# Will this change to a Trainium2 kernel pass its check?

The kernel runs 3 model parts in a row (sdxl, openelm, qwen317) on the 8 cores of one Trainium2 chip. It is written with Tile and Bass and kept as a source tree under src/, which a build step joins into one file. The check builds it, runs it in the instruction-level simulator with the race detector on, and compares the outputs with a reference. The source before the change passes.

## The change

~~~diff
--- a/src/common/fold.py
+++ b/src/common/fold.py
@@ -48,11 +48,20 @@
     a = act.did(act.eng.activation(r, r, Act.Exp, scale=-0.5))
     if put:
         put()
-    dve.wait(dve, dve.did(dve.eng.scalar_tensor_tensor(out=halves(xg[:]), in0=pair[:, :, 0:320], scalar=tot[:, 0:1], in1=halves(gain), op0=Alu.subtract, op1=Alu.mult)))
-    beat(s, dve, stage)
+    def centre(c):
+        for b in range(2):
+            lo, hi = max(c.start, 320 * b), min(c.stop, 320 * b + 320)
+            if lo < hi:
+                n = dve.did(dve.eng.scalar_tensor_tensor(out=xg[:, lo:hi], in0=pair[:, b, lo - 320 * b:hi - 320 * b], scalar=tot[:, 0:1], in1=gain[:, lo:hi], op0=Alu.subtract, op1=Alu.mult))
+        return n
+    pieces, counts = [slice(128 * a, 128 * b) for a, b in cuts], []
+    centred = centre(pieces[0])
     dve.wait(act, a)
-    pieces = [slice(128 * a, 128 * b) for a, b in cuts]
-    return [dve.did(dve.eng.scalar_tensor_tensor(out=xn[:, c], in0=xg[:, c], scalar=r, in1=bias[:, c], op0=Alu.mult, op1=Alu.add)) for c in pieces]
+    for c, after in zip(pieces, pieces[1:] + [None]):
+        dve.wait(dve, centred)
+        counts.append(dve.did(dve.eng.scalar_tensor_tensor(out=xn[:, c], in0=xg[:, c], scalar=r, in1=bias[:, c], op0=Alu.mult, op1=Alu.add)))
+        centred = centre(after) if after else None
+    return counts
 def turn(s, xn, ready, cuts, outs, banks):
     pe, done = s.pe, []
     for (a, b), bank, n, lane, out in zip(cuts, banks, ready, (s.act, s.dve, s.act), outs):
--- a/src/common/outputs.py
+++ b/src/common/outputs.py
@@ -5,10 +5,9 @@
 def others(k, i, own):
     half = lambda ap, c: ap.rearrange("(h n) (c f) -> c n h f", h=2, c=2)[c, own:]
     return [(half(k.outs[i], c), half(k.received[i], c)) for c in range(2)]
-def store(k, rows, last=False):
-    queues = (k.sp, k.act) if last else (k.sp,)
-    for rank, _ in arms(k, mybir.EngineType.SP, *[mybir.EngineType.Activation] * last):
+def store(k, rows):
+    for rank, _ in arms(k, mybir.EngineType.SP):
         if not rank:
-            for i, (out, src) in enumerate(rows):
-                queues[i % len(queues)].dma_start(out=out, in_=src)
+            for out, src in rows:
+                k.sp.dma_start(out=out, in_=src)
 
--- a/src/openelm/ffn.py
+++ b/src/openelm/ffn.py
@@ -35,13 +35,15 @@
     t = k.t
     with section(k, "openelm_ffn") as s:
         s.act.eng.preload_act_table(Act.Silu)
-        warm(s, 4, "e_ffn")
+        warm(s, 7, "e_ffn")
         s.dve.did(s.dve.eng.memset(t["e_hid"][64:128, len(ROWS) - 1, :], 0.0))
         banks = Banks(s, "e_ffn")
         ready = up(s, banks)
         partial_sums(s, banks, lambda a, m: t["e_hid"][:, a, 128 * m:128 * m + 128], lambda a: t["e_wdn"][:, a, :], range(len(ROWS)), ready,
                      pieces(t), (s.act, s.dve, s.act))
         rows_of_qwen.start(s)
+        s.pe.wait(*banks.free[t.uses["e_ffn"]["late"][0]])
+        warm(s, 3, "e_ffn", "late")
         s.finished(s.pe, "ident", "identf", "resid", "e_hRa", "e_hRb", "e_wg", "e_wu", "e_wdn", "e_hid")
         s.finished(s.act, "e_sil", *k.pair)
         s.finished(s.dve, "e_sil", "e_hid", *k.pair)
--- a/src/openelm/plan.py
+++ b/src/openelm/plan.py
@@ -4,7 +4,7 @@
              ("kv_turned", (1,), ("small",)), ("q_turned", (2,), ("turned",))],
     "e_attn": [("scores", (0, 1, 2), ()), ("spare", (5,), ()), ("turned", (3, 4, 5), ("spare",)), ("values", (6,), ()), ("sums", (7,), ()),
                ("mixed", (6, 0, 3), ("values", "scores", "turned")), ("small", (1,), ("scores",)), ("rows_turned", (2,), ("scores",))],
-    "e_ffn": [("picked", (7,), ()), ("spare", (6,), ()), ("ring", tuple(range(7)), ("spare",))],
+    "e_ffn": [("picked", (7,), ()), ("spare", (6,), ()), ("ring", tuple(range(7)), ("spare",)), ("late", (0,), ("ring",))],
 }
 REGIONS = [
     ("e_wq", 25600, [128, 12, 768], BF16, "s_ag", "e_in"),
--- a/src/qwen317/ffn.py
+++ b/src/qwen317/ffn.py
@@ -117,5 +117,5 @@
         s.finished(pe, k.pair[2], t["pickQ"], t["resid"], t["ident"], t["sumQ"], t["q_rsR"])
 def store_out(k):
     out = k.outs[2].rearrange("(r t) (q f) -> (t q) r f", r=8, q=4)
-    store(k, [(out[32 * i:32 * i + 32], k.t["y2R"][32 * i:32 * i + 32]) for i in range(2)], last=True)
+    store(k, [(out, k.t["y2R"][:])])
 
--- a/src/sdxl/cross.py
+++ b/src/sdxl/cross.py
@@ -109,11 +109,10 @@
         n = project(s, pair, mix, w, range(BLOCKS, 2 * BLOCKS), banks=(b,))[0]
         s.ready(lane, lane.take(pe, n, t[f"coS{b}"][:], pair[:, b, 0:320]), t[f"coS{b}"])
     send(0, act)
+    send(1, dve)
     g.turn(1, normed)
     put[1] = g.put(1, dve)
-    own = [g.mix(0, put[0], act)]
-    send(1, dve)
-    own.append(g.mix(1, put[1], act))
+    own = [g.mix(0, put[0], act), g.mix(1, put[1], act)]
     for each, part in zip(own, (range(0, 3), range(3, 5))):
         pe.wait(*each)
         project(s, t.pair_of("cross", "next"), mix, w, part, first=False, last=False)
--- a/src/sdxl/ln1.py
+++ b/src/sdxl/ln1.py
@@ -9,10 +9,20 @@
         n = dve.did(dve.eng.bn_stats(out=bn[:, i, :], in_=x[:, 320 * i:320 * i + 320]))
     dve.wait(dve, n)
     return dve.did(dve.eng.bn_aggr(out=st[:, 0:2], in_=bn))
-def rstd(s, st, n):
+def sums(s, x, junk, st):
+    act = s.act
+    act.did(act.eng.activation(junk[0], x, Act.Copy, accum_out=st[:, 0:1]))
+    return act.did(act.eng.activation(junk[1], x, Act.Square, accum_out=st[:, 1:2]))
+def moments(s, n, sums, st):
+    dve = s.dve
+    dve.wait(s.act, n)
+    dve.wait(dve, dve.did(dve.eng.tensor_scalar(out=sums, in0=sums, scalar1=1.0 / 1280, scalar2=None, op0=Alu.mult)))
+    dve.did(dve.eng.tensor_copy(st[:, 0:1], sums[:, 0:1]))
+    return dve.did(dve.eng.scalar_tensor_tensor(out=st[:, 1:2], in0=sums[:, 0:1], scalar=sums[:, 0:1], in1=sums[:, 1:2], op0=Alu.mult, op1=Alu.subtract))
+def rstd(s, st, n, sign):
     act, r = s.act, st[:, 2:3]
     act.wait(s.dve, n)
-    act.wait(act, act.did(act.eng.activation(r, st[:, 1:2], Act.Ln, bias=s.k.eps[EPS])))
+    act.wait(act, act.did(act.eng.activation(r, st[:, 1:2], Act.Ln, scale=sign, bias=s.k.eps[EPS])))
     return act.did(act.eng.activation(r, r, Act.Exp, scale=-0.5))
 def turn(s, normed):
     k, t, pe, act, dve = s.k, s.k.t, s.pe, s.act, s.dve
@@ -40,8 +50,10 @@
     s.act.eng.preload_act_table_set("natural_log_exp_and_others")
     copy = turn_vectors(s, 0, t.bank("ln1", "vectors"))
     warm(s, 11, "ln1", cut=2)
-    found = [rstd(s, st[:, 4 * j:4 * j + 4], stats(s, t[f"x{j}"], st[:, 4 * j:4 * j + 4], st[:, 8 + 24 * j:32 + 24 * j].rearrange("p (a b) -> p a b", b=6)))
-             for j in range(2)]
+    junk = [t["hT"][:, a:a + 5, :].rearrange("p k n -> p (k n)") for a in (0, 5)]
+    summed = sums(s, t["x1"][:, :], junk, st[:, 32:34])
+    found = [rstd(s, st[:, 0:4], stats(s, t["x0"], st[:, 0:4], st[:, 8:32].rearrange("p (a b) -> p a b", b=6)), 1.0)]
+    found.append(rstd(s, st[:, 4:8], moments(s, summed, st[:, 32:34], st[:, 4:8]), -1.0))
     normed = []
     for j in range(2):
         dve.wait(s.act, found[j])
~~~

## Review

The diff adds a second warm in src/openelm/ffn.py on a bank named late and a wait on banks.free. Lines 1 to 60 of that file are read first: what stands ahead of the new wait on the tensor engine, and which banks does the section use?

~~~text
$ cat -n src/openelm/ffn.py | sed -n '1,60p'
1	from src.common.banks import Banks
2	from src.common.exchange import around, pieces_to_owners
3	from src.common.kernel import Act
4	from src.common.matmul import gated, partial_sums
5	from src.common.order import section
6	from src.common.warm import warm
7	from src.openelm.config import KT, ROWS, SENT, TOKENS
8	from src.qwen317 import rows as rows_of_qwen
9	def up(s, banks):
10	    t, last, first = s.k.t, len(ROWS) - 1, SENT[0]
11	    pieces_ = [t[f"e_hR{c}"][:].rearrange("p r (i m t) -> p i m r t", i=n, m=2) for c, n in zip("ab", SENT)]
12	    h = [piece[:, i] for piece, n in zip(pieces_, SENT) for i in range(n)]
13	    inside = [[(0, w, 128 * a)] for a in range(last) for w in ("e_wg", "e_wu")] + [[(0, "e_wg", 384), (64, "e_wu", 384)]]
14	    taken = [banks.take() for _ in inside]
15	    def product(b, steps):
16	        n = 128 // len(inside[b])
17	        for i in steps:
18	            for p, w, col in inside[b]:
19	                inst = s.pe.eng.matmul(taken[b][1][p:p + n, 0:TOKENS], t[w][:, 3 * (i % 4) + i // 4, col:col + n], h[i],
20	                                       start=i == 0, stop=i == KT - 1)
21	        return s.pe.did(inst) if steps[-1] == KT - 1 else None
22	    for b in range(len(inside)):
23	        product(b, range(first))
24	    done, rest = {-2: 0, -1: 0}, range(first, KT)
25	    for a in range(last):
26	        gate, up_ = ((taken[b][0], taken[b][1][:, 0:TOKENS], product(b, rest)) for b in (2 * a, 2 * a + 1))
27	        done[a] = gated(s, banks, gate, up_, t["e_sil"][:, a % 2, :], done[a - 2], t["e_hid"][:, a, :], Act.Silu)
28	    (q, ps), n = taken[-1], product(len(inside) - 1, rest)
29	    done[last] = gated(s, banks, (q, ps[0:64, 0:TOKENS], n), (q, ps[64:128, 0:TOKENS], n), t["e_sil"][64:128, last % 2, :], done[last - 2],
30	                       t["e_hid"][0:64, last, :], Act.Silu)
31	    return {a: (s.dve, done[a]) for a in range(last + 1)}
32	def pieces(t):
33	    return [(0, 0, t["e_rsS0"]), (1, 0, t["e_rsS1a"]), (1, 768, t["e_rsS1b"])]
34	def run(k):
35	    t = k.t
36	    with section(k, "openelm_ffn") as s:
37	        s.act.eng.preload_act_table(Act.Silu)
38	        warm(s, 4, "e_ffn")
39	        s.dve.did(s.dve.eng.memset(t["e_hid"][64:128, len(ROWS) - 1, :], 0.0))
40	        banks = Banks(s, "e_ffn")
41	        ready = up(s, banks)
42	        partial_sums(s, banks, lambda a, m: t["e_hid"][:, a, 128 * m:128 * m + 128], lambda a: t["e_wdn"][:, a, :], range(len(ROWS)), ready,
43	                     pieces(t), (s.act, s.dve, s.act))
44	        rows_of_qwen.start(s)
45	        s.finished(s.pe, "ident", "identf", "resid", "e_hRa", "e_hRb", "e_wg", "e_wu", "e_wdn", "e_hid")
46	        s.finished(s.act, "e_sil", *k.pair)
47	        s.finished(s.dve, "e_sil", "e_hid", *k.pair)
48	def rows(k):
49	    return [(k.t["e_hR" + x][:], k.t["e_hS" + x][:].rearrange("p k n -> p (k n)")) for x in "ab"]
50	def exchange(k, output):
51	    t = k.t
52	    return around(k, pieces_to_owners([(t["e_rsRa"], [(0, t["e_rsS0"])]), (t["e_rsRb"], [(0, t["e_rsS1a"]), (768, t["e_rsS1b"])])]), stream="sums",
53	                  output=output, delay=5)
54	def total(s):
55	    t, pe = s.k.t, s.pe
56	    p = t.bank("q_intake", "sums")[:, 0:384]
57	    pe.eng.matmul(p, t["identf"][:, :], t["resid"][:, 0:384], start=True, stop=False)
58	    for m, name in enumerate(("e_rsRa", "e_rsRb")):
59	        for q in range(4):
60	            inst = pe.eng.matmul(p[32 * q:32 * q + 32, :], t["sumE"][:, m].rearrange("p e t -> p (e t)"), t[name][:, 384 * q:384 * q + 384], start=False, stop=m == 1)
~~~

The tensor engine runs up and partial_sums before the new wait, over a ring of banks. The file imports Banks from src/common/banks.py: what does banks.free hold, and how does take move through the ring?

~~~text
$ cat -n src/common/banks.py | sed -n '1,40p'
1	class Banks:
2	    def __init__(self, s, stage):
3	        order = s.k.t.uses[stage]["ring"]
4	        self.s, self.order, self.i, self.free = s, list(order), 0, {}
5	    def take(self):
6	        q = self.order[self.i % len(self.order)]
7	        self.i += 1
8	        if q in self.free:
9	            self.s.pe.wait(*self.free[q])
10	        return q, self.s.k.pair[q // 2][:, q % 2, :]
11	    def read(self, q, lane, n):
12	        self.free[q] = (lane, n)
13	        return lane, n
~~~

The same file imports partial_sums and gated from src/common/matmul.py: which banks do they take, and which reader frees each one and when?

~~~text
$ cat -n src/common/matmul.py | sed -n '1,60p'
1	from src.common.kernel import Alu
2	def accumulate(s, ps, lhs, rhs, steps, first=True, last=True, ready=None):
3	    steps = list(steps)
4	    for i in steps:
5	        if ready:
6	            s.pe.wait(*ready[i])
7	        inst = s.pe.eng.matmul(ps, lhs(i), rhs(i), start=first and i == steps[0], stop=last and i == steps[-1])
8	    return s.pe.did(inst) if last else None
9	def gated(s, banks, gate, up, tmp, free, out, func, gate_bias=None, up_bias=None):
10	    act, dve, (gq, gp, g), (uq, up_, u) = s.act, s.dve, gate, up
11	    act.wait(s.pe, g)
12	    act.wait(dve, free)
13	    a = act.did(act.eng.activation(tmp, gp, func, **({} if gate_bias is None else dict(bias=gate_bias))))
14	    dve.wait(s.pe, u)
15	    dve.wait(act, a)
16	    if up_bias is None:
17	        n = dve.did(dve.eng.tensor_tensor(out=out, in0=up_, in1=tmp, op=Alu.mult))
18	    else:
19	        n = dve.did(dve.eng.scalar_tensor_tensor(out=out, in0=up_, scalar=up_bias, in1=tmp, op0=Alu.add, op1=Alu.mult))
20	    if banks:
21	        banks.read(gq, act, a)
22	        banks.read(uq, dve, n)
23	    return n
24	def partial_sums(s, banks, lhs, w, steps, ready, pieces, lanes):
25	    for m, c0, out in pieces:
26	        used = {}
27	        for n, a in enumerate(range(0, out.shape[-1], 512)):
28	            width = min(512, out.shape[-1] - a)
29	            q, ps = banks.take()
30	            c = accumulate(s, ps[:, 0:width], lambda i: lhs(i, m), lambda i: w(i)[:, c0 + a:c0 + a + width], steps, ready=ready)
31	            lane = lanes[n % len(lanes)]
32	            used[lane.name] = banks.read(q, lane, lane.take(s.pe, c, out[:, a:a + width], ps[:, 0:width]))
33	        for lane, c in used.values():
34	            s.ready(lane, c, out)
~~~

The diff passes a fourth argument, late, to warm, which is imported from src/common/warm.py: what does that argument select, and what does warm write?

~~~text
$ cat -n src/common/warm.py | sed -n '1,40p'
1	def warm(s, n, stage, use="spare", cut=1):
2	    ident, width = s.k.t["ident"], 4 // cut
3	    moving = ident[:, :].unsqueeze(1).broadcast_to([128, width, 128])
4	    bank = s.k.t.bank(stage, use)[:, 0:128 * width]
5	    for _ in range(n * cut):
6	        s.pe.eng.matmul(bank, ident[:, :], moving, start=True, stop=True)
7	def beat(s, lane, stage, n=1, use="spare"):
8	    s.pe.wait(lane)
9	    warm(s, n, stage, use)
10	def paced(s, n, stage, use="spare"):
11	    t, act, before = s.k.t, s.act, [0, 0]
12	    for i in range(n):
13	        act.wait(act, before.pop(0))
14	        before.append(act.n + 1)
15	        act.did(act.eng.copy(t["pace"][:, 256 * (i % 2):256 * (i % 2) + 256], t["epsc"][0:1, 0:1].broadcast_to([1, 256])))
16	        beat(s, act, stage, use=use)
17	    s.finished(act, "pace", "epsc")
~~~

Banks.take waits for the lane recorded in free, take moves through the ring, read records a bank's reader in free, and warm writes up to 512 columns of t.bank(stage, use) with no wait of its own. The diff next rewrites centring in src/common/fold.py: which banks are pair, and who writes banks after the first returned count?

~~~text
$ cat -n src/common/fold.py | sed -n '1,80p'
1	from src.common.arena import BF16
2	from src.common.kernel import Act, Alu
3	from src.common.warm import beat, warm
4	def halves(ap):
5	    return ap.rearrange("p (a n) -> p a n", a=2)
6	def start_from(s, pair, resid, ident, bias):
7	    for b in range(2):
8	        s.pe.eng.matmul(pair[:, b, 0:320], ident[:, :], resid[:, 320 * b:320 * b + 320], start=True, stop=False)
9	    add_row(s, pair, bias)
10	def add_row(s, pair, row, alone=False):
11	    t = s.k.t
12	    for b in range(2):
13	        inst = s.pe.eng.matmul(pair[:, b, 0:320], t["lanes7"][:, row, :], t["rows7"][:, 320 * b:320 * b + 320], start=alone, stop=alone)
14	    return s.pe.did(inst)
15	def project(s, pair, lhs, w, steps, first=True, last=True, banks=range(2)):
16	    pe, counts = s.pe, []
17	    for b in banks:
18	        for i in steps:
19	            for c in range(2):
20	                col = 640 * c + 320 * b
21	                inst = pe.eng.matmul(pair[64 * c:64 * c + 64, b, 0:320], lhs(i), w(i)[:, col:col + 320],
22	                                     start=first and i == steps[0], stop=last and i == steps[-1])
23	        counts.append(pe.did(inst))
24	    return counts
25	def layer_norm(s, pair, n, gain, bias, xg, xn, cuts, st, small, stage, eps, ahead=None, beside=None):
26	    k, pe, act, dve = s.k, s.pe, s.act, s.dve
27	    bn, mom, tot = st[:, 0:12].rearrange("p (a b) -> p a b", b=6), st[:, 12:14], st[:, 14:18]
28	    ahead() if ahead else warm(s, 2, stage)
29	    for b in range(2):
30	        dve.wait(pe, n[b])
31	        m = dve.did(dve.eng.bn_stats(out=bn[:, b, :], in_=pair[:, b, 0:320]))
32	        beat(s, dve, stage, 1 + (ahead is not None and b))
33	    dve.wait(dve, m)
34	    dve.wait(dve, dve.did(dve.eng.bn_aggr(out=mom, in_=bn)))
35	    m = dve.did(dve.eng.scalar_tensor_tensor(out=mom[:, 1:2], in0=mom[:, 0:1], scalar=mom[:, 0:1], in1=mom[:, 1:2], op0=Alu.mult, op1=Alu.add))
36	    pe.wait(dve, m)
37	    m = pe.did(pe.eng.matmul(small[:, 0:2], k.t["pair2"][:, :], mom, start=True, stop=True))
38	    put = beside() if beside else None
39	    warm(s, 2, stage)
40	    dve.wait(pe, m)
41	    dve.wait(dve, dve.did(dve.eng.tensor_copy(tot[:, 0:2], small[:, 0:2])))
42	    beat(s, dve, stage, 2)
43	    m = dve.did(dve.eng.scalar_tensor_tensor(out=tot[:, 2:3], in0=tot[:, 0:1], scalar=tot[:, 0:1], in1=tot[:, 1:2], op0=Alu.mult, op1=Alu.subtract))
44	    beat(s, dve, stage)
45	    act.wait(dve, m)
46	    r = tot[:, 3:4]
47	    act.wait(act, act.did(act.eng.activation(r, tot[:, 2:3], Act.Ln, scale=-1.0, bias=k.eps[eps])))
48	    a = act.did(act.eng.activation(r, r, Act.Exp, scale=-0.5))
49	    if put:
50	        put()
51	    dve.wait(dve, dve.did(dve.eng.scalar_tensor_tensor(out=halves(xg[:]), in0=pair[:, :, 0:320], scalar=tot[:, 0:1], in1=halves(gain), op0=Alu.subtract, op1=Alu.mult)))
52	    beat(s, dve, stage)
53	    dve.wait(act, a)
54	    pieces = [slice(128 * a, 128 * b) for a, b in cuts]
55	    return [dve.did(dve.eng.scalar_tensor_tensor(out=xn[:, c], in0=xg[:, c], scalar=r, in1=bias[:, c], op0=Alu.mult, op1=Alu.add)) for c in pieces]
56	def turn(s, xn, ready, cuts, outs, banks):
57	    pe, done = s.pe, []
58	    for (a, b), bank, n, lane, out in zip(cuts, banks, ready, (s.act, s.dve, s.act), outs):
59	        ps = bank.bitcast(BF16)[:, 0:128 * (b - a)].rearrange("p (j n) -> p j n", j=b - a)
60	        pe.wait(*n)
61	        for j in range(a, b):
62	            inst = pe.eng.transpose(ps[:, j - a, :], xn[:, 128 * j:128 * j + 128], s.k.t["ident"][:, :])
63	        done.append((lane, lane.take(pe, pe.did(inst), out, ps.rearrange("p j (c n) -> p j c n", c=2))))
64	    return done
~~~

From the cross.py hunk in the diff: send(1, dve) moves ahead of g.turn and of g.mix(0). What do send, g.put and g.mix wait for, and which banks and tiles do they share?

~~~text
$ cat -n src/sdxl/cross.py | sed -n '48,127p'
48	        self.at[g] = s.pe.did(inst)
49	    def maxima(self, g):
50	        self.found[g] = minus_max(self.s, self.at[g], self.ps[g], self.nmax[:, self.blocks(g)])
51	    def exponentials(self, g):
52	        cols, n = self.blocks(g), GROUPS[g][2]
53	        self.exps[g] = exponentials(self.s, self.found[g], [self.ps[g][:, b, :] for b in range(n)], self.cells("cP", g), self.nmax[:, cols], self.tot[:, cols])
54	    def normalize(self, g):
55	        cols = self.blocks(g)
56	        return self.s.dve, divide(self.s, self.exps[g], self.cells("cP", g), self.tot[:, cols], self.inv[:, cols])
57	    def turn(self, g, ready):
58	        s, n = self.s, GROUPS[g][2]
59	        s.pe.wait(*ready)
60	        self.ps[g] = s.k.t.bank("cross", "turned", g).bitcast(BF16).rearrange("p (b n) -> p b n", b=8)[:, 0:n, :]
61	        for b, cell in enumerate(self.cells("cP", g)):
62	            inst = s.pe.eng.transpose(self.ps[g][:, b, :], cell, s.k.t["ident"][:, :])
63	        self.at[g] = s.pe.did(inst)
64	    def put(self, g, lane):
65	        return lane, lane.take(self.s.pe, self.at[g], self.s.k.t["cPT"][:, self.blocks(g), :], self.ps[g])
66	    def mix(self, g, ready, lane):
67	        s, t, (_, first, n), bank = self.s, self.s.k.t, GROUPS[g], g % 2
68	        s.pe.wait(*ready)
69	        if bank in self.mixed:
70	            s.pe.wait(*self.mixed[bank])
71	        mp = t.bank("cross", "mixed", g).rearrange("p (b n) -> p b n", b=8)
72	        for b, cell in enumerate(self.cells("cPT", g)):
73	            for p in range(2):
74	                col = 128 * (first + b) + 64 * p
75	                inst = s.pe.eng.matmul(mp[64 * p:64 * p + 64, b, :], t["cvH"][:, col:col + 64], cell[:, 64 * p:64 * p + 64], start=True, stop=True)
76	        self.mixed[bank] = lane, lane.take(s.pe, s.pe.did(inst), t["cmT"][:, self.blocks(g), :], mp[:, 0:n, :])
77	        return self.mixed[bank]
78	def attend(s):
79	    t, pe, act, dve, g = s.k.t, s.pe, s.act, s.dve, Groups(s)
80	    q = [g.queries(0, act), g.queries(1, dve)]
81	    s.ready(pe, pe.n, t["h2Sa"], t["h2Sb"])
82	    g.scores(0, q[0])
83	    g.maxima(0)
84	    g.exponentials(0)
85	    for i in (2, 3):
86	        pe.wait(*q[i - 2])
87	        q.append(g.queries(i, dve))
88	    s.ready(pe, pe.n, t["s_wcq"])
89	    for i in (2, 3, 1):
90	        g.scores(i, q[i])
91	    warm(s, 5, "cross")
92	    for i in (2, 3):
93	        g.maxima(i)
94	        g.exponentials(i)
95	    g.turn(0, g.normalize(0))
96	    warm(s, 3, "cross")
97	    g.maxima(1)
98	    g.exponentials(1)
99	    for i in (2, 3):
100	        g.turn(i, g.normalize(i))
101	    put = {2: g.put(2, dve), 3: g.put(3, act)}
102	    theirs = g.mix(2, put[2], dve), g.mix(3, put[3], act)
103	    put[0] = g.put(0, act)
104	    normed = g.normalize(1)
105	    pair, mix, w = t.pair_of("cross", "theirs"), (lambda i: t["cmT"][:, i, :]), (lambda i: t["s_wco"][:, i % BLOCKS, :])
106	    for each in theirs:
107	        pe.wait(*each)
108	    def send(b, lane):
109	        n = project(s, pair, mix, w, range(BLOCKS, 2 * BLOCKS), banks=(b,))[0]
110	        s.ready(lane, lane.take(pe, n, t[f"coS{b}"][:], pair[:, b, 0:320]), t[f"coS{b}"])
111	    send(0, act)
112	    g.turn(1, normed)
113	    put[1] = g.put(1, dve)
114	    own = [g.mix(0, put[0], act)]
115	    send(1, dve)
116	    own.append(g.mix(1, put[1], act))
117	    for each, part in zip(own, (range(0, 3), range(3, 5))):
118	        pe.wait(*each)
119	        project(s, t.pair_of("cross", "next"), mix, w, part, first=False, last=False)
120	def run(k):
121	    t, others = k.t, (k.pair[0], k.pair[1], k.pair[3])
122	    with section(k, "cross") as s:
123	        s.early(s.act, t["cqT"][:, 0, 0:1], t["cP"][:, 0, 0:1], t["stc"][:, 10:11], t["c_xn"][:, 0:1])
124	        s.early(s.dve, t["cqT"][:, 3, 0:1], t["stc"][:, 0:1], t["c_xn"][:, 1:2])
125	        attend(s)
126	        s.finished(s.pe, "h2Ra", "h2Rb", "ckT", "cqT", "cP", "cPT", "cmT", "cvH", "s_wco", "ident", *k.pair)
127	        s.seal(s.act, s.dve)
~~~

From the ln1.py hunk in the diff: the scalar engine now writes junk into hT and sums into st columns 32 to 34. What waits order those writes with later writers and readers of hT, st, x0 and x1?

~~~text
$ cat -n src/sdxl/ln1.py | sed -n '1,75p'
1	from src.common.arena import BF16
2	from src.common.consts import turn_vectors, vec
3	from src.common.kernel import Act, Alu
4	from src.common.warm import warm
5	from src.sdxl.config import EPS
6	def stats(s, x, st, bn):
7	    dve = s.dve
8	    for i in range(4):
9	        n = dve.did(dve.eng.bn_stats(out=bn[:, i, :], in_=x[:, 320 * i:320 * i + 320]))
10	    dve.wait(dve, n)
11	    return dve.did(dve.eng.bn_aggr(out=st[:, 0:2], in_=bn))
12	def rstd(s, st, n):
13	    act, r = s.act, st[:, 2:3]
14	    act.wait(s.dve, n)
15	    act.wait(act, act.did(act.eng.activation(r, st[:, 1:2], Act.Ln, bias=s.k.eps[EPS])))
16	    return act.did(act.eng.activation(r, r, Act.Exp, scale=-0.5))
17	def turn(s, normed):
18	    k, t, pe, act, dve = s.k, s.k.t, s.pe, s.act, s.dve
19	    banks = t.banks("ln1", "turned")
20	    views = [b.bitcast(BF16).rearrange("p (k n) -> p k n", k=4) for b in banks]
21	    turned, ready = {}, {}
22	    for j in range(2):
23	        pe.wait(dve, normed[j])
24	        for kk in range(10):
25	            inst = pe.eng.transpose(views[kk // 4][:, kk % 4, 128 * j:128 * j + 128], t[f"xn{j}"][:, 256 * (kk // 2) + kk % 2:256 * (kk // 2) + 256:2], t["ident"][:, :])
26	            if kk % 4 == 3 or kk == 9:
27	                turned[kk // 4] = pe.did(inst)
28	    for kk in range(10):
29	        out, src = t["hT"][:, kk, :], views[kk // 4][:, kk % 4, :]
30	        g, b = (vec(k, name, 5 * (kk % 2) + kk // 2) for name in ("sdxl_g_a", "sdxl_b_a"))
31	        if kk < 4:
32	            act.wait(pe, turned[kk // 4])
33	            ready[kk] = act, act.did(act.eng.activation(out, src, Act.Identity, bias=b, scale=g))
34	        else:
35	            dve.wait(pe, turned[kk // 4])
36	            ready[kk] = dve, dve.did(dve.eng.tensor_scalar(out=out, in0=src, scalar1=g, scalar2=b, op0=Alu.mult, op1=Alu.add))
37	    return {kk: ready[kk] for kk in (4, 0, 5, 6, 1, 7, 2, 8, 3, 9)}
38	def run(s):
39	    t, st, dve = s.k.t, s.k.t["st1"], s.dve
40	    s.act.eng.preload_act_table_set("natural_log_exp_and_others")
41	    copy = turn_vectors(s, 0, t.bank("ln1", "vectors"))
42	    warm(s, 11, "ln1", cut=2)
43	    found = [rstd(s, st[:, 4 * j:4 * j + 4], stats(s, t[f"x{j}"], st[:, 4 * j:4 * j + 4], st[:, 8 + 24 * j:32 + 24 * j].rearrange("p (a b) -> p a b", b=6)))
44	             for j in range(2)]
45	    normed = []
46	    for j in range(2):
47	        dve.wait(s.act, found[j])
48	        normed.append(dve.did(dve.eng.tensor_scalar(out=t[f"xn{j}"][:, :], in0=t[f"x{j}"][:, :], scalar1=st[:, 4 * j:4 * j + 1],
49	                                                    scalar2=st[:, 4 * j + 2:4 * j + 3], op0=Alu.subtract, op1=Alu.mult)))
50	    copied = copy()
51	    dve.wait(dve, copied)
52	    s.act.wait(dve, copied)
53	    return turn(s, normed)
~~~

Three hazards stand out: in cross, send(1) loses mix(0)'s wait on put[0]; in fold, counts[0] precedes later reads of pair; in e_ffn, the late warm may overwrite something rows_of_qwen.start put in bank 0. Ln1 junk and the store queue remain. Which banks do the plans give these stages?

~~~text
$ grep -rnE '"(theirs|turned|mixed|next|late|vectors|ring|sums|normed|small)", \(|"(cross|q_intake|ln1|ln2|ln3|e_ffn|attn|self|q_in)": \[|def start\(|(^|[^a-z_])layer_norm\(|def (bank|pair_of|banks)\(|"(hT|st1|xg|c_xg|y2R|e_hid)",|store\(k' src
src/sdxl/rows.py:8:    n = layer_norm(s, sums, n, t["norm4"][:, 2 * i, :], t["norm4"][:, 2 * i + 1, :], t["xg"], xn, cuts, t["stl"], t.bank("rows", "small"), "rows", EPS, **shadow)
src/sdxl/rows.py:48:        s.finished(s.dve, "norm4", "xg", "stl", "c_xn", *k.pair[0:3])
src/sdxl/rows.py:62:        s.finished(s.dve, "resid", "norm4", "xg", "stl", "f_xn", "cmT", *k.pair[1:3])
src/sdxl/plan.py:3:    "ln1": [("turned", (0, 1, 2), ()), ("vectors", (7,), ()), ("spare", (6,), ())],
src/sdxl/plan.py:5:    "attn": [("scores", (0, 1), ()), ("turned", (2, 3), ()), ("mixed", (4, 4, 4), ()), ("spare", (7,), ()), ("product", (6,), ()),
src/sdxl/plan.py:7:    "rows": [("sums", (0, 1), ()), ("spread", (2, 3, 4, 5), ()), ("small", (2,), ("spread",)),
src/sdxl/plan.py:8:             ("keys_turned", (7,), ()), ("turned", (3, 2, 7), ("spread", "small", "keys_turned")), ("next", (4, 5), ("spread",)), ("spare", (6,), ())],
src/sdxl/plan.py:9:    "cross": [("next", (4, 5), ()), ("queries", (6, 7, 6, 7), ()), ("scores", (0, 1, 2, 3), ()), ("spare", (7,), ("queries",)),
src/sdxl/plan.py:10:              ("turned", (0, 1, 2, 3), ("scores",)), ("mixed", (6, 7, 6, 7), ("queries", "spare")), ("theirs", (2, 3), ("turned",))],
src/sdxl/plan.py:11:    "ffn": [("spare", (7,), ()), ("vectors", (6,), ()), ("ring", tuple(range(8)), ("spare", "vectors"))],
src/sdxl/plan.py:30:    ("xg", 105472, [128, 640], F32, "s_rows", "s_rows"),
src/sdxl/plan.py:38:    ("st1", 132608, [128, 64], F32, "s_self", "s_self"),
src/sdxl/plan.py:40:    ("hT", 177152, [128, 10, 256], BF16, "s_self", "s_self"),
src/sdxl/qkv.py:48:        s.finished(s.pe, "s_wq", "s_wk", "s_wv", "hT", "xn0", "xn1", "ident", "vstage0", "mem")
src/sdxl/qkv.py:49:        s.finished(act, "hT", "st1", "vecs0", "epsc", "memT")
src/sdxl/qkv.py:50:        s.finished(dve, "hT", "st1", "vecs0", "x0", "x1", "xn0", "xn1")
src/qwen317/intake.py:33:    store(k, hand_over.rows_out(k) + own + others(k, 1, 16))
src/qwen317/rows.py:6:def start(s):
src/qwen317/plan.py:3:    "q_intake": [("sums", (0,), ()), ("small", (3,), ()), ("turned", (4,), ()), ("spare", (5,), ())],
src/qwen317/plan.py:4:    "q_ffn": [("gated", (0, 1, 2, 3), ()), ("turned", (4, 5), ()), ("spare", (7,), ()), ("down", (6, 7, 0, 1), ("gated", "spare"))],
src/qwen317/plan.py:5:    "q_sum": [("sums", (2, 3), ()), ("spare", (4,), ())],
src/qwen317/plan.py:14:    ("y2R", 53248, [64, 8, 512], BF16, "q_ffn", "end"),
src/qwen317/ffn.py:120:    store(k, [(out[32 * i:32 * i + 32], k.t["y2R"][32 * i:32 * i + 32]) for i in range(2)], last=True)
src/common/outputs.py:8:def store(k, rows, last=False):
src/common/arena.py:19:    def banks(self, stage, use):
src/common/arena.py:21:    def bank(self, stage, use, i=0):
src/common/arena.py:23:    def pair_of(self, stage, use, i=0):
src/common/order.py:7:    def start(self):
src/common/fold.py:25:def layer_norm(s, pair, n, gain, bias, xg, xn, cuts, st, small, stage, eps, ahead=None, beside=None):
src/openelm/attn.py:60:def start(s):
src/openelm/plan.py:3:    "e_in": [("picked", (0,), ()), ("small", (1,), ()), ("turned", (2,), ()), ("spare", (3,), ()), ("products", (4, 5), ()), ("sums", (6, 7), ()),
src/openelm/plan.py:5:    "e_attn": [("scores", (0, 1, 2), ()), ("spare", (5,), ()), ("turned", (3, 4, 5), ("spare",)), ("values", (6,), ()), ("sums", (7,), ()),
src/openelm/plan.py:6:               ("mixed", (6, 0, 3), ("values", "scores", "turned")), ("small", (1,), ("scores",)), ("rows_turned", (2,), ("scores",))],
src/openelm/plan.py:7:    "e_ffn": [("picked", (7,), ()), ("spare", (6,), ()), ("ring", tuple(range(7)), ("spare",))],
src/openelm/plan.py:45:    ("e_hid", 190208, [128, 4, 256], BF16, "e_ffn", "e_ffn"),
src/openelm/ffn.py:47:        s.finished(s.dve, "e_sil", "e_hid", *k.pair)
~~~

The e_ffn run calls rows_of_qwen.start(s), imported from src/qwen317/rows.py, just before the new wait and warm. Does start leave anything on the tensor engine or in a PSUM bank that the warm on bank 0 can overwrite?

~~~text
$ cat -n src/qwen317/rows.py | sed -n '1,50p'
1	from src.common.quarter import Picked
2	PIECES = [(0, 0, 0, 0, 384), (0, 384, 1, 0, 128), (1, 0, 1, 128, 256), (1, 256, 2, 0, 256),
3	          (2, 0, 2, 256, 128), (2, 128, 3, 0, 384), (3, 0, 0, 0, 384), (3, 384, 1, 0, 128)]
4	def picked(s):
5	    return Picked(s, s.k.t.bank("e_ffn", "picked"), PIECES)
6	def start(s):
7	    t = s.k.t
8	    picked(s).add(lambda q: t["identf"][:, 32 * q:32 * q + 32], lambda q, f: t["resid"][:, f], first=True)
9	def finish(s):
10	    t, p = s.k.t, picked(s)
11	    return p.ps, p.add(lambda q: t["sumE"][:, 0].rearrange("p e t -> p (e t)"), lambda q, f: t["e_rsRa"][:, 384 * q + f.start:384 * q + f.stop], last=True)
~~~

start fills the picked bank, 7, so the late warm on bank 0 spares it; theirs are banks 2 and 3, whose turned groups put[2] and put[3] were awaited through theirs before send(0). Open: what does finished in src/common/order.py do for k.pair?

~~~text
$ cat -n src/common/order.py | sed -n '1,80p'
1	from contextlib import contextmanager
2	from concourse import mybir
3	class Lane:
4	    def __init__(self, name, eng, sem):
5	        self.name, self.eng, self.sem = name, eng, sem
6	        self.start()
7	    def start(self):
8	        self.n, self.seen = 0, {}
9	    def did(self, inst):
10	        inst.then_inc(self.sem, 1)
11	        self.n += 1
12	        return self.n
13	    def wait(self, lane, n=None):
14	        n = lane.n if n is None else n
15	        if self.seen.get(lane.name, 0) < n:
16	            self.eng.wait_ge(lane.sem, n)
17	            self.seen[lane.name] = n
18	    def copy(self, out, src, scale=None):
19	        if self.name == "act":
20	            return self.did(self.eng.copy(out, src) if scale is None else self.eng.activation(out, src, mybir.ActivationFunctionType.Copy, scale=scale))
21	        if scale is None:
22	            return self.did(self.eng.tensor_copy(out, src))
23	        return self.did(self.eng.tensor_scalar(out=out, in0=src, scalar1=scale, scalar2=None, op0=mybir.AluOpType.mult))
24	    def take(self, pe, n, out, src, scale=None):
25	        self.wait(pe, n)
26	        return self.copy(out, src, scale)
27	class Section:
28	    def __init__(self, k, done):
29	        self.k, self.done, self.last, self.sealed = k, done, [], []
30	        self.pe, self.act, self.dve, self.pool = (k.lanes[n] for n in ("pe", "act", "dve", "pool"))
31	        for lane in k.lanes.values():
32	            lane.start()
33	    def ready(self, lane, n, *tensors):
34	        self.done.setdefault((lane.sem, n), []).extend(t[:] for t in tensors)
35	    def finished(self, lane, *tensors):
36	        self.last.append((lane, [self.k.t[t] if isinstance(t, str) else t for t in tensors]))
37	    def early(self, lane, *parts):
38	        for part in parts:
39	            if lane.name == "act":
40	                lane.did(lane.eng.copy(part, self.k.t["epsc"][0:part.shape[0], 0:1]))
41	            else:
42	                lane.did(lane.eng.memset(part, 0.0))
43	        lane.wait(lane)
44	    def touch(self, bank, *tensors):
45	        for t in tensors:
46	            col = self.k.t[t][:, 0, 0:1]
47	            self.pe.eng.matmul(bank[0:1, 0:1], col, col, start=True, stop=True)
48	    def seal(self, *lanes):
49	        self.sealed += lanes
50	    def close(self):
51	        for lane in self.sealed:
52	            mark = self.k.t["seal_" + lane.name]
53	            lane.did(lane.eng.copy(mark[:], self.k.t["epsc"][0:1, 0:1]) if lane.name == "act" else lane.eng.memset(mark[:], 0.0))
54	            self.finished(lane, mark)
55	        for lane, tensors in self.last:
56	            self.ready(lane, lane.n, *tensors)
57	@contextmanager
58	def section(k, name):
59	    done = {}
60	    with k.tc.tile_critical(name=name, done=done):
61	        s = Section(k, done)
62	        yield s
63	        s.close()
~~~

The grep named src/sdxl/rows.py line 8 as a caller of layer_norm and the rows plan with sums in banks 0 and 1, spread in 2 to 5 and turned in 3, 2 and 7. Does the tensor engine write banks 0 or 1 after counts[0] but before the last centring read of the pair?

~~~text
$ cat -n src/sdxl/rows.py | sed -n '1,64p'
1	from src.common.fold import add_row, halves, layer_norm, start_from, turn
2	from src.common.order import section
3	from src.common.warm import warm
4	from src.sdxl import cross
5	from src.sdxl.config import EPS, GATHER_CUTS, PAIR_CUTS
6	def norm(s, sums, n, i, xn, cuts, pieces, **shadow):
7	    t = s.k.t
8	    n = layer_norm(s, sums, n, t["norm4"][:, 2 * i, :], t["norm4"][:, 2 * i + 1, :], t["xg"], xn, cuts, t["stl"], t.bank("rows", "small"), "rows", EPS, **shadow)
9	    n = turn(s, xn, [(s.dve, m) for m in n], cuts, [x[:].rearrange("p c j n -> p j c n") for x in pieces], t.banks("rows", "turned"))
10	    for (lane, m), x in zip(n, pieces):
11	        s.ready(lane, m, x)
12	def spread(s):
13	    t, put = s.k.t, []
14	    for i in range(4):
15	        pair, lane = t.pair_of("rows", "spread", i % 2), (s.dve, s.act)[i % 2]
16	        if i > 1:
17	            s.pe.wait(*put[i - 2])
18	        n = add_row(s, pair, 2 + i, alone=True)
19	        put.append((lane, lane.take(s.pe, n, halves(t["norm4"][:, i, :]), pair[:, :, 0:320])))
20	        if i < 2:
21	            warm(s, 1, "rows", cut=2)
22	    s.pe.wait(*put[2])
23	    s.pe.wait(*put[3])
24	def add_partial(s, pair, last=True):
25	    t, counts = s.k.t, []
26	    for m in range(2):
27	        for b in range(2):
28	            for c in range(2):
29	                col = 640 * c + 320 * b
30	                inst = s.pe.eng.matmul(pair[64 * c:64 * c + 64, b, 0:320], t["sumF"][:, m].rearrange("p h e t -> p (h e t)"), t[f"opR{m}"][:, col:col + 320], start=False, stop=last and m == 1)
31	            if m:
32	                counts.append(s.pe.did(inst))
33	    return counts
34	def first(k):
35	    t = k.t
36	    with section(k, "rows") as s:
37	        sums, again = t.pair_of("rows", "sums"), t.pair_of("rows", "next")
38	        start_from(s, sums, t["xr"], t["turnX"], 0)
39	        spread(s)
40	        start_from(s, again, t["xr"], t["turnX"], 0)
41	        add_row(s, again, 1)
42	        n = add_partial(s, sums)
43	        norm(s, sums, n, 0, t["c_xn"], PAIR_CUTS, (t["h2Sa"], t["h2Sb"]), ahead=lambda: add_partial(s, again, last=False),
44	             beside=lambda: cross.turn_keys(s))
45	        s.finished(s.pe, "opR0", "opR1", "sumF", "xr", "turnX", "rows7", "lanes7", "ident", "pair2", "ckH", "c_xn", "stl", *k.pair)
46	        s.seal(s.act, s.dve)
47	        s.finished(s.act, "stl", "epsc", "norm4", "ckT", *k.pair[1:3])
48	        s.finished(s.dve, "norm4", "xg", "stl", "c_xn", *k.pair[0:3])
49	def last(k):
50	    t = k.t
51	    with section(k, "rows_end") as s:
52	        sums, counts = t.pair_of("rows", "next"), []
53	        s.early(s.dve, t["cmT"][:, 0, 0:1])
54	        s.early(s.act, t["cmT"][:, 1, 0:1])
55	        for b in range(2):
56	            counts.append(s.pe.did(s.pe.eng.matmul(sums[:, b, 0:320], t["ident"][:, :], t[f"coR{b}"][:], start=False, stop=True)))
57	        norm(s, sums, counts, 1, t["f_xn"], GATHER_CUTS, (t["h3Sa"], t["h3Sb"], t["h3Sc"]))
58	        s.dve.did(s.dve.eng.tensor_copy(halves(t["resid"][:]), sums[:, :, 0:320]))
59	        s.finished(s.pe, "coR0", "coR1", "ident", "pair2", "f_xn", "stl", *k.pair[1:])
60	        s.seal(s.act)
61	        s.finished(s.act, "stl", "epsc", "cmT", k.pair[1], k.pair[3])
62	        s.finished(s.dve, "resid", "norm4", "xg", "stl", "f_xn", "cmT", *k.pair[1:3])
~~~

The grep named src/sdxl/qkv.py lines 48 to 50, where the scalar engine finishes hT and st1 but not x1, which it now reads in sums. Does the vector engine's finish of x1 follow the scalar engine's read?

~~~text
$ cat -n src/sdxl/qkv.py | sed -n '1,56p'
1	from src.common.exchange import beside, to_sibling
2	from src.common.matmul import accumulate
3	from src.common.order import section
4	from src.common.warm import warm
5	from src.sdxl import cross_kv, ln1
6	from src.sdxl.config import HALF, HEADS, SCALE
7	def run(k):
8	    t = k.t
9	    with section(k, "qkv") as s:
10	        act, dve = s.act, s.dve
11	        ready = ln1.run(s)
12	        warm(s, 2, "qkv")
13	        hT = lambda kk: t["hT"][:, kk, :]
14	        def project(what, i, m, n, lhs, rhs, lane, out, scale=None):
15	            ps = t.bank("qkv", what, i)[0:m, 0:n]
16	            lane.take(s.pe, accumulate(s, ps, lhs, rhs, ready, ready=ready), out, ps, scale)
17	        for i in range(2):
18	            cols = slice(128 * i, 128 * i + 128)
19	            project("k", i, 128, HALF, lambda kk: t["s_wk"][:, kk, cols], hT, (act, dve)[i % 2], t["kTo"][:, i, :])
20	        s.ready(act, act.n, t["kTo"])
21	        s.ready(dve, dve.n, t["kTo"])
22	        keys = act.n, dve.n
23	        for j in range(2):
24	            project("v", j, 128, 64 * HEADS, lambda kk: t["hT"][:, kk, 128 * j:128 * j + 128], lambda kk: t["s_wv"][:, kk, :],
25	                    (dve, act)[j], t["vo"][:, j, :])
26	        s.ready(act, act.n, t["vo"])
27	        s.ready(dve, dve.n, t["vo"])
28	        for i in range(2):
29	            cols = slice(128 * i, 128 * i + 128)
30	            project("q", i, 128, HALF, lambda kk: t["s_wq"][:, kk, cols], hT, (dve, act)[i % 2], t["qT"][:, i, :], SCALE)
31	        s.ready(act, act.n, t["qT"])
32	        s.ready(dve, dve.n, t["qT"])
33	        s.pe.wait(act, keys[0])
34	        s.pe.wait(dve, keys[1])
35	        cross_kv.turn(s, 0)
36	        ps = t.bank("qkv", "last")[:, 0:HALF]
37	        for kk in ready:
38	            for a, w in ((0, "s_wk"), (64, "s_wq")):
39	                inst = s.pe.eng.matmul(ps[a:a + 64, :], t[w][:, kk, 256:320], hT(kk), start=kk == list(ready)[0], stop=kk == list(ready)[-1])
40	        n = s.pe.did(inst)
41	        s.ready(dve, dve.take(s.pe, n, t["kTo2"][:], ps[0:64, :]), t["kTo2"])
42	        s.ready(act, act.take(s.pe, n, t["qT2"][:], ps[64:128, :], SCALE), t["qT2"])
43	        for lane in (act, dve):
44	            s.ready(lane, lane.n, k.pair[0], k.pair[1], k.pair[3])
45	        cross_kv.turn(s, 1)
46	        s.ready(act, act.n, k.pair[2])
47	        s.seal(act, dve)
48	        s.finished(s.pe, "s_wq", "s_wk", "s_wv", "hT", "xn0", "xn1", "ident", "vstage0", "mem")
49	        s.finished(act, "hT", "st1", "vecs0", "epsc", "memT")
50	        s.finished(dve, "hT", "st1", "vecs0", "x0", "x1", "xn0", "xn1")
51	def exchange(k):
52	    t = k.t
53	    def rows(to):
54	        src = t[f"x{to // 4}"][32 * (to % 4):32 * (to % 4) + 32, :]
55	        return [(t["xr"][64 * c + 32:64 * c + 64, :], src[:, 640 * c:640 * c + 640]) for c in range(2)]
56	    pairs = [(t["kTr"], t["kTo"]), (t["vr"], t["vo"]), (t["kTr2"], t["kTo2"])]
~~~

The placement code in src/common/arena.py stayed unread, as did the code behind tile_critical. The lines that were read show no lost order for cross, fold, ln1 or the late warm; these two parts are weighed as open. Does the changed kernel pass the check?

## Verdict

1. Late warm in e_ffn: it writes bank 0. Banks.read stores the latest reader (banks.py 11-13), the tensor engine waits for it, and start fills picked, bank 7 (plan.py 7, rows.py 6-8). q_intake has sums in bank 0, and total opens it with start=True (openelm/ffn.py 56-57). Closed inside the section.
2. fold.py: later pieces now read the sums pair after counts[0]. After counts[0], turn writes banks 3, 2, 7 (sdxl/plan.py 8), while sums are 0, 1 and next 4, 5. small in bank 2 is read at line 41, before counts[0]. Each xn piece waits for its centring and for r. Closed.
3. cross.py: send(1) uses bank 3 of theirs (2, 3). The waits for theirs follow mix(2) and mix(3), which wait for put[2] and put[3], the readers of turned banks 2 and 3. Its cmT blocks are awaited too. No cycle appears on the vector engine. Closed.
4. ln1.py: junk fills hT before the real hT. The vector engine waits for found, later than sums, before its hT writes; the scalar engine waits on its own later counts. Columns 32-34 lie past 8-32. The negated variance meets scale -1. Closed.
5. store: one SP queue instead of two; arms and the DMA shape were not read. Open, likely harmless.
6. Entry waits of x1 and hT on the scalar engine, and arena.py, were not read. Open, and the largest risk; likely tile_critical covers it. Likely outcome: passes.

Forecast: passes.

## The check

~~~text
tile_stack_sdxl_openelm_qwen317.py: 42 modules, 1976 lines
Relative error of output 0 in the simulator: 4.924e-03
Relative error of output 1 in the simulator: 6.198e-03
Relative error of output 2 in the simulator: 7.278e-03
1 passed
~~~

## What the pass rests on

The check passed, with relative errors of 4.924e-03, 6.198e-03 and 7.278e-03. It did not show which order the late warm rests on. Without the wait on banks.free in src/openelm/ffn.py, does any other order keep the warm on bank 0 apart from the last copy out of that bank?

The added wait in src/openelm/ffn.py holds the tensor engine until the lane that banks.free records for bank 0 has copied its partial sums out of it. warm has no wait of its own and writes 512 columns of that bank. start uses bank 7 and adds no wait for that copy in the lines read. Without the wait, the warm matmuls likely overwrite bank 0 with nothing ordering them after the copy, and the race detector should report RaceCondition between the matmul and the read.

~~~diff
--- a/src/openelm/ffn.py
+++ b/src/openelm/ffn.py
@@ -42,7 +42,6 @@
         partial_sums(s, banks, lambda a, m: t["e_hid"][:, a, 128 * m:128 * m + 128], lambda a: t["e_wdn"][:, a, :], range(len(ROWS)), ready,
                      pieces(t), (s.act, s.dve, s.act))
         rows_of_qwen.start(s)
-        s.pe.wait(*banks.free[t.uses["e_ffn"]["late"][0]])
         warm(s, 3, "e_ffn", "late")
         s.finished(s.pe, "ident", "identf", "resid", "e_hRa", "e_hRb", "e_wg", "e_wu", "e_wdn", "e_hid")
         s.finished(s.act, "e_sil", *k.pair)
~~~

The build should succeed, and the run should stop with a PsumBankConflict on PSUM bank 0 between a warm matmul of the tensor engine and the copy of partial sums in the openelm_ffn section.

~~~text
tile_stack_sdxl_openelm_qwen317.py: 42 modules, 1975 lines
E   concourse.bass_interp.WorkerRaceCondition: Worker process crashed during simulation: 1 (exit code 1), 2 (exit code 1), 3 (exit code 1), 4 (exit code 1), 5 (exit code 1), 6 (exit code 1), 7 (exit code 1), 8 (exit code 1)
E   Worker 1 raised bass_rust.PsumBankConflict: PSUM bank conflict (core 0): PE WRITE(pair0) and the earlier Activation READ(pair0) both use PSUM bank 0, partitions 0-31, and nothing orders them: the earlier instruction is Activation instruction #131 and engine PE is only synchronized with Activation instructions through #130. Two engines may not access one 2048-byte PSUM bank within the same 32-partition quadrant at the same time, reads included and whether or not their bytes overlap (here partitions 0-127 on Activation and 0-127 on PE): the bank is one single-ported RAM per partition and the hardware does not arbitrate. On trn2 the NEFF runs to completion and NRT reports TRAINIUM_NC_ERROR_TYPE_PSUM_COLLISION (NRT_EXEC_COMPLETED_WITH_ERR, code 1004), a colliding read can return corrupted data and a colliding Activation or DVE write is mostly dropped; measured for every pairing of a PE write, an Activation read or write and a DVE read or write in one block, clean across quadrants and across banks. Order the two with a semaphore wait, or put them on different banks. (neuron-cc's sched
E   Prior Instruction I-6605 : ACT TensorCopy wait:S[stream5]>=80 out=[dt.bfloat16@timed_kernel/e_rsS0_231_set:[[1536, 128], [1, 512]]] in=[dt.float32@pair0_set:[[1024, 128], [1, 512]]]  update:S[lane_act]++1 layer=timed_kernel
E   Current Instruction I-6652 :  PE Matmult out=[dt.float32@pair0_set:[[1024, 128], [1, 512]]] in=[dt.bfloat16@timed_kernel/ident_94_set:[[128, 128], [0, 4], [1, 128]], dt.bfloat16@timed_kernel/ident_94_set:[[128, 128], [1, 128]]] start_tensor_calc=True stop_tensor_calc=True tile_size=(128, 128) tile_position=(0, 0)  layer=timed_kernel
E   Prior READ AP: PhysicalAccessPattern(ap=[[1024, 128], [1, 512]], offset=0, dtype=dt.float32, dynamic_ap_info=None, memref='pair0', memsetref='pair0_set', shape_register=None, bass_ap=None)
E   Current WRITE AP: PhysicalAccessPattern(ap=[[1024, 128], [1, 512]], offset=0, dtype=dt.float32, dynamic_ap_info=None, memref='pair0', memsetref='pair0_set', shape_register=None, bass_ap=None)
E   Prior Instruction Traceback:
E     File "test_sim_stack_sdxl_openelm_qwen317.py", line 1161, in test_tile_stack_sdxl_openelm_qwen317
E       _rtest()
E     File "test_sim_stack_sdxl_openelm_qwen317.py", line 867, in test_tile_stack_sdxl_openelm_qwen317
E       _ret = tile_stack_sdxl_openelm_qwen317_kernel(tc, ins, outs)
E     File "src/main.py:14, in tile_stack_sdxl_openelm_qwen317_kernel
E       schedule__run(common_kernel__Kernel(tc, ins, outs, schedule__STEPS))
E     File "src/schedule.py:58, in schedule__run
E       openelm_ffn__run(k)
E     File "src/openelm/ffn.py:42, in openelm_ffn__run
E       common_matmul__partial_sums(s, banks, lambda a, m: t["e_hid"][:, a, 128 * m:128 * m + 128], lambda a: t["e_wdn"][:, a, :], range(len(openelm_config__ROWS)), ready,
E     File "src/common/matmul.py:32, in common_matmul__partial_sums
E       used[lane.name] = banks.read(q, lane, lane.take(s.pe, c, out[:, a:a + width], ps[:, 0:width]))
E     File "src/common/order.py:26, in take
E       return self.copy(out, src, scale)
E     File "src/common/order.py:20, in copy
E       return self.did(self.eng.copy(out, src) if scale is None else self.eng.activation(out, src, common_order__mybir.ActivationFunctionType.Copy, scale=scale))
E   Current Instruction Traceback:
E     File "test_sim_stack_sdxl_openelm_qwen317.py", line 1161, in test_tile_stack_sdxl_openelm_qwen317
E       _rtest()
E     File "test_sim_stack_sdxl_openelm_qwen317.py", line 867, in test_tile_stack_sdxl_openelm_qwen317
E       _ret = tile_stack_sdxl_openelm_qwen317_kernel(tc, ins, outs)
E     File "src/main.py:14, in tile_stack_sdxl_openelm_qwen317_kernel
E       schedule__run(common_kernel__Kernel(tc, ins, outs, schedule__STEPS))
E     File "src/schedule.py:58, in schedule__run
E       openelm_ffn__run(k)
E     File "src/openelm/ffn.py:45, in openelm_ffn__run
E       common_warm__warm(s, 3, "e_ffn", "late")
E     File "src/common/warm.py:6, in common_warm__warm
E       s.pe.eng.matmul(bank, ident[:, :], moving, start=True, stop=True)
E   (The other workers' errors are in this exception's `raised`, and on stderr.)
1 failed
~~~

## Why

In src/openelm/ffn.py the late warm writes PSUM bank 0, and the wait on banks.free ahead of it holds the tensor engine until the last recorded read of that bank is done. With the wait the check passed. With it alone removed, worker 1 raised PsumBankConflict: nothing ordered the warm matmul after the scalar engine's copy of bank 0 into e_rsS0, since the tensor engine was synchronized with that engine only through instruction #130 and the copy is #131. The runs do not isolate why the edits in fold.py, cross.py, ln1.py and outputs.py hold. To carry away: Banks.take waits for the reader recorded for a bank while warm has no wait of its own, and in these runs a warm placed on a ring bank after the partial sums held with a wait for that bank's recorded reader and failed without it.

Read before the verdict: src/openelm/ffn.py:1-60, src/common/banks.py:1-40, src/common/matmul.py:1-60, src/common/warm.py:1-40, src/common/fold.py:1-80, src/sdxl/cross.py:48-127, src/sdxl/ln1.py:1-75, src/qwen317/rows.py:1-50, src/common/order.py:1-80, src/sdxl/rows.py:1-64, src/sdxl/qkv.py:1-56.
